# Will this change to a Trainium2 kernel pass its check?

The kernel runs 3 model parts in a row (whispd, granmoe, helium) on the 8 cores of one Trainium2 chip. It is written with Tile and Bass and kept as a source tree under src/, which a build step joins into one file. The check builds it, runs it in the instruction-level simulator with the race detector on, and compares the outputs with a reference. The source before the change passes.

## The change

~~~diff
--- a/src/granmoe/combine.py
+++ b/src/granmoe/combine.py
@@ -6,14 +6,16 @@
     wait(k, k.dve, ("moe.y", 1))
     k.dve.tensor_copy(out=t.part_m[:, 0:512], in_=k.ps[0][:, :]).then_inc(k.sem("moe.part"), 1)
     wait(k, k.act, ("moe.y", 2))
-    k.act.copy(out=t.part_m[:, 512:1024], in_=k.ps[1][:, :]).then_inc(k.sem("moe.part"), 1)
+    k.act.copy(out=t.part_m[:, 512:736], in_=k.ps[1][:, 0:224]).then_inc(k.sem("moe.part"), 1)
+    wait(k, k.dve, ("moe.y", 2))
+    k.dve.tensor_copy(out=t.part_m[:, 736:1024], in_=k.ps[1][:, 224:512]).then_inc(k.sem("moe.part"), 1)
 def scatter_helium(k):
-    wait(k, k.pool, ("moe.part", 2))
+    wait(k, k.pool, ("moe.part", 3))
     exchange.scatter(k, "x2_in", k.t.x2_in[:], k.t.part_m[1:49:2, :], "R (S i) c -> S (R i) c")
 def gather_helium(k):
     t = k.t
     exchange.landed(k, k.pe, "x2_in")
-    wait(k, k.pe, ("moe.part", 2))
+    wait(k, k.pe, ("moe.part", 3))
     for c in range(8):
         last = chain(k.pe, k.ps[2][:, 3 * c : 3 * c + 3], [(t.x2_in[:, c:1024:8], t.fold3[:])], opens=c == 0)
     last.then_inc(k.sem("x2.pe"), 1)
--- a/src/granmoe/experts.py
+++ b/src/granmoe/experts.py
@@ -51,13 +51,12 @@
     wait(k, k.pe, ("moe.hid_t", e + 1))
     if e == 0:
         residual(k)
-    for n in (0, 1):
-        for c in range(4):
-            if n == 0:
-                need(k, k.pe, index, f"wd{e}.{c}")
+    for c in range(4):
+        need(k, k.pe, index, f"wd{e}.{c}")
+        for n in (0, 1):
             last = chain(k.pe, k.ps[n][:, :], [(t.hidden_t[:, e % 2, c, :], getattr(t, f"wd{e}")[:, c, 512 * n : 512 * n + 512])])
-        if e == EXPERTS - 1:
-            last.then_inc(k.sem("moe.y"), 1)
+            if e == EXPERTS - 1 and c == 3:
+                last.then_inc(k.sem("moe.y"), 1)
 def emit(k, index):
     products(k, 0, ORDERS[0][:4], index)
     tokens.sums(k)
--- a/src/helium/attend.py
+++ b/src/helium/attend.py
@@ -11,7 +11,7 @@
     wait(k, k.pe, ("hel.dve", 5), ("hel.act", 4))
     chain(k.pe, k.ps[3][0:PAIRS, 0:B], [(flat(t.q_rot), t.k_new[:])], opens=True).then_inc(k.sem("hel.s"), 1)
     for b in range(B):
-        last = chain(k.pe, k.ps[2][:, b:PAIRS:32], [(t.keys_t[:, b, 0:E], t.q_rot[:, :, b])], opens=b == 0)
+        last = chain(k.pe, k.ps[2][:, b:PAIRS:32], [(t.keys_t[:, b, :], t.q_rot[:, :, b])], opens=b == 0)
     last.then_inc(k.sem("hel.pe"), 1)
     wait(k, k.dve, ("hel.s", 1))
     k.dve.scalar_tensor_tensor(out=t.newest[:], in0=k.ps[3][0:PAIRS, 0:B], scalar=1.0, in1=t.batch[:], op0=MUL, op1=MUL, accum_out=t.s_new[:]).then_inc(h, 1)
--- a/src/helium/cache.py
+++ b/src/helium/cache.py
@@ -31,5 +31,6 @@
     engine = k.act if n == 1 else k.dve
     wait(k, engine, ("cache.turned", n + 1), ("mlp.down", 2))
     copy = engine.copy if n == 1 else engine.tensor_copy
-    copy(out=t.keys_t[:, GROUP * n : GROUP * n + GROUP, 0:E], in_=bank[:, :].rearrange("e (b s) -> e b s", b=GROUP)).then_inc(k.sem("cache.copied" if n == 1 else "cache.copied_dve"), 1)
+    out = t.keys_t[:].rearrange("e b s -> e (b s)").rearrange("e (p i) -> e i p", i=24)[:, GROUP * n : GROUP * n + GROUP, :]
+    copy(out=out, in_=bank[:, :].rearrange("e (i p) -> e i p", i=GROUP)).then_inc(k.sem("cache.copied" if n == 1 else "cache.copied_dve"), 1)
 
--- a/src/helium/loads.py
+++ b/src/helium/loads.py
@@ -9,9 +9,10 @@
         rows += [(out[odd:128:2, :], src) for odd in (0, 1)]
     return rows
 def caches(k):
-    out = []
-    for name in ("k", "v"):
-        src, dst = k.ins[f"helium_{name}_past"].rearrange("b o s e -> s (b o) e"), getattr(k.t, name + "_cache")
+    t, out = k.t, []
+    for name, pattern in (("k", "b o s e -> (b o s) e"), ("v", "b o s e -> s (b o) e")):
+        src, dst = k.ins[f"helium_{name}_past"].rearrange(pattern), getattr(t, name + "_cache")
+        src = src.rearrange("(p i) e -> p i e", i=24) if name == "k" else src
         out += [Load(f"{name}_cache.{n}", dst[:, 8 * n : 8 * n + 8, :], src[:, 8 * n : 8 * n + 8, :], READ_OUT) for n in range(3)]
     return out
 def weights(k):
--- a/src/helium/plan.py
+++ b/src/helium/plan.py
@@ -9,7 +9,7 @@
     ("k_cache", [128, 24, 128], BF16),
     ("v_cache", [128, 24, 128], BF16),
     ("woh", [128, 16, 256], BF16),
-    ("keys_t", [128, 24, 130], BF16),
+    ("keys_t", [128, 24, 128], BF16),
     ("q_rot", [128, 2, 32], BF16),
     ("x2_in", [24, 1024], BF16),
     ("x2", [24, 1024], BF16),
--- a/src/pace.py
+++ b/src/pace.py
@@ -1,7 +1,7 @@
 from src.common.stream import RING
 STEPS = (
     ("wco.0", 6, ()),
-    ("wup.2", 8, (("kv.vals", 6),)),
+    ("wup.4", 8, (("kv.vals", 6),)),
     ("wd0.0", 8, (("cross.mix_t", 1),)),
     ("wd1.0", 8, (("mlp.part", 2),)),
     ("wd1.2", 8, (("hand.act", 1), ("hand.dve", 1))),
--- a/src/schedule.py
+++ b/src/schedule.py
@@ -90,8 +90,8 @@
         cross_kv.values_copied(k, i)
         if i == 2:
             out_proj.seed_x(k, index)
-        if i % 2:
-            cross_kv.piece(k, i // 2)
+        if i != 2:
+            cross_kv.piece(k, max(i - 2, 0))
         if i == 3:
             cross_q.seed(k)
             norms.other_gains(k)
@@ -155,7 +155,7 @@
     output.emit(k, index)
 def settle_whispd(k):
     within = exchange.WITHIN
-    exchange.left(k, k.pool, ("heads", within), *((f"kv.in{n}", 2 * exchange.ACROSS) for n in range(len(cross_kv.PIECES))), ("heads2", within), ("slices", within))
+    exchange.left(k, k.pool, ("heads", within), *((f"kv.in{n}", count) for n, count in enumerate(cross_kv.ARRIVED)), ("heads2", within), ("slices", within))
     exchange.left_by_some(k, "y0t", 2 * within, handover.READERS)
     exchange.left_by_some(k, "y0", 8, handover.READERS)
     exchange.left_by_some(k, "y0_rest", 8, handover.OTHERS)
--- a/src/whispd/cross_attn.py
+++ b/src/whispd/cross_attn.py
@@ -5,7 +5,7 @@
 from src.common.order import wait
 from src.common.transpose import turn
 from src.whispd.config import E, HEADS, ROWS, SCALE, TILES, WIDE
-from src.whispd.cross_kv import values
+from src.whispd.cross_kv import ARRIVED, values
 ROUNDS = 3
 ORDER = tuple((h, j) for h in range(HEADS) for j in range(ROUNDS))
 RING = 2
@@ -15,8 +15,8 @@
     bank = k.ps[2 + n % RING]
     if n < ORDER.index((0, j)) + 1:
         wait(k, k.pe, *(((("cq.act", 2), ("kv.keys", 8), ("consts.below", 12)), (("kv.keys", 12),), ())[j]))
-        for piece in ((), (0,), (1, 2))[j]:
-            exchange.landed(k, k.pe, f"kv.in{piece}", 2 * exchange.ACROSS)
+        if j:
+            exchange.landed(k, k.pe, f"kv.in{j - 1}", ARRIVED[j - 1])
     if n >= RING:
         wait(k, k.pe, ("cross.max", n - RING + 1))
     chain(k.pe, bank[0:ROWS, :].rearrange("q (i r) -> q i r", i=4), [(t.queries_c[:, h, :], t.keys_c[:, 4 * j : 4 * j + 4, h, :])], opens=True).then_inc(k.sem("cross.s"), 1)
--- a/src/whispd/cross_kv.py
+++ b/src/whispd/cross_kv.py
@@ -7,7 +7,8 @@
 from src.whispd.config import E, HEADS, WIDE
 from src.whispd.qkv import pair_and_third
 OWN = 6
-PIECES = ((0, 2), (2, 4), (4, 6))
+PIECES = ((0, 2, 0), (2, 4, 1), (4, 5, 1), (5, 6, 1))
+ARRIVED = [2 * exchange.ACROSS * sum(n == m for _, _, m in PIECES) for n in (0, 1)]
 KEYS = (6, 0, 6, 5, 6, 5)
 VALUES = (0, 2, 3, 2, 3, 2)
 def values(t, i):
@@ -44,10 +45,10 @@
     by_head = k.ps[VALUES[i]][:, 0:192].rearrange("r (h e) -> r h e", h=HEADS)
     k.act.copy(out=values(k.t, i)[:, :, 0:E], in_=by_head).then_inc(k.sem("kv.vals"), 1)
 def piece(k, n):
-    t, (lo, hi) = k.t, PIECES[n]
+    t, (lo, hi, count) = k.t, PIECES[n]
     wait(k, k.pool, ("kv.keys", 2 * hi), ("kv.vals", hi))
     flat = lambda ap: ap.rearrange("p i h e -> p (i h e)")
-    exchange.across_halves(k, f"kv.in{n}", [
+    exchange.across_halves(k, f"kv.in{count}", [
         (flat(t.keys_c[0:E, OWN + lo : OWN + hi]), flat(t.keys_c[0:E, lo:hi])),
         tuple(t.values_c[:, a + lo : a + hi].rearrange("p i w -> p (i w)") for a in (OWN, 0)),
     ])
--- a/src/whispd/mlp.py
+++ b/src/whispd/mlp.py
@@ -5,7 +5,7 @@
 from src.common.prenorm import ORDER, ready
 from src.common.stream import need
 from src.whispd.config import B_DOWN, B_UP, ROWS
-from src.whispd.cross_kv import PIECES
+from src.whispd.cross_kv import ARRIVED
 from src.whispd.out_proj import HALVES
 def seed(k):
     t = k.t
@@ -26,7 +26,7 @@
             last = chain(k.pe, _hidden(k, m), [(t.wup[:, c, 128 * m : 128 * m + 128], t.h_t[:, c, 0:96])])
         if m % 3 == 2:
             last.then_inc(k.sem("mlp.up"), 1)
-    exchange.left(k, k.act, *((f"kv.in{n}", 2 * exchange.ACROSS) for n in range(len(PIECES))))
+    exchange.left(k, k.act, *((f"kv.in{n}", count) for n, count in enumerate(ARRIVED)))
     for i in range(2):
         wait(k, k.act, ("mlp.up", i + 1))
         k.act.activation(out=t.hid_t[:, 3 * i : 3 * i + 3, :], in_=k.ps[4 + i][:, 0:288].rearrange("f (m q) -> f m q", m=3), func=FN.Gelu_apprx_tanh).then_inc(k.sem("mlp.act"), 1)
~~~

## Review

The diff shrinks keys_t from 130 to 128 columns in src/helium/plan.py and reorders the key cache by i and p. Which lines in src name keys_t, k_cache, part_m, kv.in, PIECES or moe.part, and so which readers and writers does each changed shape, order or count have?

~~~text
$ grep -rnE 'keys_t|k_cache|part_m|kv\.in|PIECES|moe\.part|moe\.y|across_halves|cache\.copied|cache\.turned' src
src/schedule.py:158:    exchange.left(k, k.pool, ("heads", within), *((f"kv.in{n}", 2 * exchange.ACROSS) for n in range(len(cross_kv.PIECES))), ("heads2", within), ("slices", within))
src/common/exchange.py:17:def across_halves(k, name, moves):
src/whispd/cross_attn.py:19:            exchange.landed(k, k.pe, f"kv.in{piece}", 2 * exchange.ACROSS)
src/whispd/cross_kv.py:10:PIECES = ((0, 2), (2, 4), (4, 6))
src/whispd/cross_kv.py:47:    t, (lo, hi) = k.t, PIECES[n]
src/whispd/cross_kv.py:50:    exchange.across_halves(k, f"kv.in{n}", [
src/whispd/mlp.py:8:from src.whispd.cross_kv import PIECES
src/whispd/mlp.py:29:    exchange.left(k, k.act, *((f"kv.in{n}", 2 * exchange.ACROSS) for n in range(len(PIECES))))
src/granmoe/experts.py:60:            last.then_inc(k.sem("moe.y"), 1)
src/granmoe/plan.py:21:    ("part_m", [128, 1024], BF16),
src/granmoe/combine.py:6:    wait(k, k.dve, ("moe.y", 1))
src/granmoe/combine.py:7:    k.dve.tensor_copy(out=t.part_m[:, 0:512], in_=k.ps[0][:, :]).then_inc(k.sem("moe.part"), 1)
src/granmoe/combine.py:8:    wait(k, k.act, ("moe.y", 2))
src/granmoe/combine.py:9:    k.act.copy(out=t.part_m[:, 512:1024], in_=k.ps[1][:, :]).then_inc(k.sem("moe.part"), 1)
src/granmoe/combine.py:11:    wait(k, k.pool, ("moe.part", 2))
src/granmoe/combine.py:12:    exchange.scatter(k, "x2_in", k.t.x2_in[:], k.t.part_m[1:49:2, :], "R (S i) c -> S (R i) c")
src/granmoe/combine.py:16:    wait(k, k.pe, ("moe.part", 2))
src/granmoe/combine.py:34:    exchange.scatter(k, "y1_in", k.t.y1_in[:], k.t.part_m[:], "R (S i) c -> S (R i) c")
src/helium/plan.py:9:    ("k_cache", [128, 24, 128], BF16),
src/helium/plan.py:12:    ("keys_t", [128, 24, 130], BF16),
src/helium/cache.py:29:    need(k, k.pe, index, f"k_cache.{n}")
src/helium/cache.py:30:    turn(k.pe, [(bank[:, E * i : E * i + E], t.k_cache[:, GROUP * n + i, :]) for i in range(GROUP)], t.ident).then_inc(k.sem("cache.turned"), 1)
src/helium/cache.py:32:    wait(k, engine, ("cache.turned", n + 1), ("mlp.down", 2))
src/helium/cache.py:34:    copy(out=t.keys_t[:, GROUP * n : GROUP * n + GROUP, 0:E], in_=bank[:, :].rearrange("e (b s) -> e b s", b=GROUP)).then_inc(k.sem("cache.copied" if n == 1 else "cache.copied_dve"), 1)
src/helium/attend.py:14:        last = chain(k.pe, k.ps[2][:, b:PAIRS:32], [(t.keys_t[:, b, 0:E], t.q_rot[:, :, b])], opens=b == 0)
src/helium/qkv.py:25:    wait(k, pe, ("cache.copied_dve", 1))
src/helium/qkv.py:37:    wait(k, pe, ("hel.dve", 3), ("rot.dve", 8), ("cache.copied_dve", 2), ("cache.copied", 1))
~~~

The first result gave keys_t as written at src/helium/cache.py:34 and read at attend.py:14, and part_m as sent twice, at combine.py:12 and 34. It did not show the body of across_halves, which src/common/exchange.py:17 defines. What do landed, left and across_halves count, and can two sends of one name be told apart?

~~~text
$ cat -n src/common/exchange.py | sed -n '1,75p'
1	from src.common import routes
2	LANDED = 16
3	EACH = 8
4	WITHIN = 4 * EACH
5	ACROSS = 16
6	ROOT = 0
7	def meet(k):
8	    k.pool.remote_sem_update_broadcast(k.sem("meet"), k.sem("meet.left"), replica_group_size=8)
9	def gather(k, name, out, src, pattern, **sizes):
10	    return k.pool.remote_dma_broadcast_einops(out, src, k.sem(name), k.sem(name + ".left"), repeat=pattern, sizes=sizes or None)
11	def scatter(k, name, out, src, pattern, **sizes):
12	    return k.pool.remote_dma_broadcast_einops(out, src, k.sem(name), k.sem(name + ".left"), rearrange=pattern, sizes=sizes or None)
13	def within_half(k, name, out_src):
14	    for arm, rank in routes.arms(k):
15	        for to in routes.by_distance(rank, range(routes.half(rank), 8, 2)):
16	            routes.send(k, arm, to, routes.engines(rank, to), *out_src(routes.group(rank), routes.group(to)), name)
17	def across_halves(k, name, moves):
18	    for arm, rank in routes.arms(k):
19	        for out, src in moves:
20	            routes.send(k, arm, rank ^ 1, routes.ALL, out, src, name)
21	def to_all(k, name, out_src_of_rank):
22	    for arm, rank in routes.arms(k):
23	        if move := out_src_of_rank(rank):
24	            for to in routes.by_distance(rank, range(8)):
25	                routes.send(k, arm, to, routes.engines(rank, to), *move, name)
26	def to_root(k, name, out_src_of_rank):
27	    for arm, rank in routes.arms(k):
28	        if move := out_src_of_rank(rank):
29	            routes.send(k, arm, ROOT, routes.engines(rank, ROOT), *move, name)
30	def landed(k, engine, name, count=LANDED):
31	    engine.wait_ge(k.sem(name), count)
32	def left(k, engine, *sends):
33	    for name, count in sends:
34	        engine.wait_ge(k.sem(name + ".left"), count)
35	def at_root(k, *arrivals):
36	    for _, rank in routes.arms(k):
37	        if rank == ROOT:
38	            for name, count in arrivals:
39	                landed(k, k.pool, name, count)
40	def out(k, name):
41	    k.pool.nop().then_inc(k.sem(f"out.{name}"), 1)
42	def left_by_some(k, name, count, ranks):
43	    for _, rank in routes.arms(k):
44	        if rank in ranks:
45	            left(k, k.pool, (name, count))
46	def blank_elsewhere(k, *tensors):
47	    for _, rank in routes.arms(k):
48	        for i, tensor in enumerate(tensors if rank != ROOT else ()):
49	            k.pool.wait_ge(k.sem("blank"), i)
50	            k.pool.memset(tensor[:], 0.0).then_inc(k.sem("blank"), 1)
51	            k.pool.wait_ge(k.sem("blank"), i + 1)
~~~

The answer from src/common/exchange.py: each across_halves move is one send that counts on the sem of its name, landed waits on name and left on name.left, so sends of one name are told apart by sum only. The diff calls piece for each i but 2, with max(i - 2, 0): which values does i take in src/schedule.py, so is piece 0 sent twice?

~~~text
$ cat -n src/schedule.py | sed -n '66,145p'
66	    cross_kv.lifted(k, 1)
67	    consts.below_keys(k, 6, 12)
68	    warm.spin(k, 6, bank=0)
69	    self_attn.rows(k)
70	    biases.values(k)
71	    self_attn.shift(k)
72	    warm.spin(k, 5, bank=0)
73	    self_attn.mix(k)
74	    cross_kv.product_keys(k, 1, index)
75	    warm.spin(k, 8, bank=3)
76	    self_attn.turned(k)
77	    cross_kv.keys_copied(k, 1)
78	    out_proj.gather(k, "heads", t.mix_t, t.mix_all, ("self.dve", 7))
79	    source_tiles(k, index)
80	    out_proj.project(k, "heads", index, "wo", t.mix_all)
81	def source_tiles(k, index):
82	    for i in range(1, 6):
83	        if i < 5:
84	            cross_kv.turned(k, i + 1, index)
85	            cross_kv.lifted(k, i + 1)
86	        if i > 1:
87	            cross_kv.product_keys(k, i, index)
88	            cross_kv.keys_copied(k, i)
89	        cross_kv.product_values(k, i, index)
90	        cross_kv.values_copied(k, i)
91	        if i == 2:
92	            out_proj.seed_x(k, index)
93	        if i % 2:
94	            cross_kv.piece(k, i // 2)
95	        if i == 3:
96	            cross_q.seed(k)
97	            norms.other_gains(k)
98	def cross_attention(k, index):
99	    t = k.t
100	    wait(k, k.pe, ("kv.keys", 12))
101	    warm.spin(k, 24, bank=6)
102	    norms.before_cross(k)
103	    cross_q.emit(k, index)
104	    warm.spin(k, 8, bank=6)
105	    cross_attn.emit(k, lambda: out_proj.seed_bias(k))
106	    cross_attn.finish(k)
107	    out_proj.gather(k, "heads2", t.mix_t2, t.mix_all2, ("cross.mix_t", 1))
108	    warm.spin(k, 34, bank=3)
109	    mlp.seed(k)
110	    granmoe_tokens.gain(k)
111	    consts.emit_folds(k)
112	    cache.rotation(k)
113	    out_proj.project(k, "heads2", index, "wco", t.mix_all2)
114	def feed_forward(k, index):
115	    warm.spin(k, NORM, bank=3)
116	    norms.before_mlp(k)
117	    tables.gelu(k)
118	    mlp.up(k, index)
119	    mlp.quarter(k)
120	    tables.logs(k)
121	    mlp.down(k, index)
122	    handover.scatter(k)
123	    fold.expert(k, 0, index)
124	    handover.emit(k)
125	    fold.expert(k, 1, index)
126	def granmoe(k, index):
127	    cache.zeros(k)
128	    exchange.blank_elsewhere(k, k.t.y0, k.t.y0_rest, k.t.y1, k.t.y2)
129	    granmoe_tokens.spread(k)
130	    granmoe_tokens.factor(k)
131	    tables.silu(k)
132	    handover.rows(k)
133	    experts.emit(k, index)
134	    combine.part(k)
135	def helium(k, index):
136	    tables.logs(k)
137	    combine.scatter_helium(k)
138	    cache.keys(k, 0, index)
139	    cache.keys(k, 1, index)
140	    combine.gather_helium(k)
141	    cache.keys(k, 2, index)
142	    warm.spin(k, 8, bank=4)
143	    helium_tokens.emit(k)
144	    combine.scattered(k)
145	    settle_whispd(k)
~~~

The answer from src/schedule.py:82-94: i runs from 1 to 5, so the pieces go out once each. New question from the cache.py hunk: group n used to write a third of keys_t, now strides over all of it, while lines 138-141 run groups 0 and 1 before gather_helium. Which banks, waits and bytes do the groups use in src/helium/cache.py?

~~~text
$ cat -n src/helium/cache.py | sed -n '1,36p'
1	from src.common.kinds import ADD, FREE, MUL
2	from src.common.order import wait
3	from src.common.stream import need
4	from src.common.transpose import turn
5	from src.helium.config import E
6	GROUP = 8
7	def zeros(k):
8	    wait(k, k.pool, ("mlp.down", 2))
9	    for i, (tensor, value) in enumerate(((k.t.q_rot, 0.0), (k.t.s_hi, 0.0), (k.t.s_lo, 0.0), (k.t.ones_all, 1.0))):
10	        wait(k, k.pool, ("cache.zero", i))
11	        k.pool.memset(tensor[:], value).then_inc(k.sem("cache.zero"), 1)
12	def rotation(k):
13	    t, dve, d = k.t, k.dve, k.sem("rot.dve")
14	    even, odd = slice(0, 127, 2), slice(1, 128, 2)
15	    wait(k, dve, ("vec.helium", 80))
16	    dve.tensor_copy(out=t.hel_gain[:], in_=t.hel_gain_in[:]).then_inc(d, 1)
17	    dve.tensor_reduce(out=t.turn_by[:, 0:1], in_=t.ident[:, even], axis=FREE, op=ADD).then_inc(d, 1)
18	    dve.tensor_copy(out=t.turn_by[:, 3:4], in_=t.cos_in[:]).then_inc(d, 1)
19	    dve.wait_ge(d, 3)
20	    dve.tensor_scalar(out=t.turn_by[:, 1:2], in0=t.turn_by[:, 0:1], scalar1=2.0, scalar2=-1.0, op0=MUL, op1=ADD).then_inc(d, 1)
21	    dve.wait_ge(d, 4)
22	    dve.tensor_tensor(out=t.turn_by[:, 2:3], in0=t.turn_by[:, 1:2], in1=t.sin_in[:], op=MUL).then_inc(d, 1)
23	    dve.tensor_scalar(out=t.turned_cos[:], in0=t.ident[:], scalar1=t.turn_by[:, 3:4], scalar2=None, op0=MUL).then_inc(d, 1)
24	    dve.wait_ge(d, 6)
25	    for out, src in ((even, odd), (odd, even)):
26	        dve.scalar_tensor_tensor(out=t.turn_all[:, out], in0=t.ident[:, src], scalar=t.turn_by[:, 2:3], in1=t.turned_cos[:, out], op0=MUL, op1=ADD).then_inc(d, 1)
27	def keys(k, n, index):
28	    t, bank = k.t, k.pb[5 + n]
29	    need(k, k.pe, index, f"k_cache.{n}")
30	    turn(k.pe, [(bank[:, E * i : E * i + E], t.k_cache[:, GROUP * n + i, :]) for i in range(GROUP)], t.ident).then_inc(k.sem("cache.turned"), 1)
31	    engine = k.act if n == 1 else k.dve
32	    wait(k, engine, ("cache.turned", n + 1), ("mlp.down", 2))
33	    copy = engine.copy if n == 1 else engine.tensor_copy
34	    copy(out=t.keys_t[:, GROUP * n : GROUP * n + GROUP, 0:E], in_=bank[:, :].rearrange("e (b s) -> e b s", b=GROUP)).then_inc(k.sem("cache.copied" if n == 1 else "cache.copied_dve"), 1)
~~~

Beside the group writes, the diff cuts keys_t from 130 to 128 columns in the list of src/helium/plan.py, which may move what lies behind it. Which lines of src list the tiles with their shapes, and which code places such a list at byte offsets?

~~~text
$ grep -rnE '^    \(".*\[[0-9A-Z_, *]+\], [A-Z0-9]+|[Aa]rena|TILES = |BESIDE|AFTER|offset' src
src/main.py:2:from src.common import arena
src/main.py:15:    slab, banks = arena.slab(nc)
src/common/arena.py:23:        tensor = nc.alloc_sbuf_tensor_at(name, list(shape), dtype, offset=FIRST + REGIONS[region][0] + at)
src/common/plan.py:1:from src.common.arena import lay
src/common/plan.py:4:    ("ident", [128, 128], BF16),
src/common/plan.py:5:    ("seat", [97, 96], BF16),
src/common/plan.py:6:    ("ones", [1, 192], BF16),
src/common/plan.py:7:    ("quarter", [1, 96], BF16),
src/common/plan.py:8:    ("mask", [96, 288], BF16),
src/common/plan.py:9:    ("mask_t", [96, 3, 96], BF16),
src/common/plan.py:10:    ("fold24", [96, 24], BF16),
src/common/plan.py:11:    ("fold16", [128, 16], BF16),
src/common/plan.py:12:    ("fold3", [24, 3], BF16),
src/common/plan.py:13:    ("batch", [64, 24], BF16),
src/common/plan.py:14:    ("ones_col", [128, 1], BF16),
src/common/plan.py:15:    ("strip", [24, 296], BF16),
src/common/context.py:2:from src.common import arena
src/common/context.py:8:        self.t = arena.place(nc, placings)
src/common/context.py:9:        self.ps, self.pb = arena.banks(psum)
src/whispd/config.py:4:TILES = 12
src/whispd/plan.py:2:from src.common.arena import lay
src/whispd/plan.py:5:    ("wq", [128, 6, 192], BF16),
src/whispd/plan.py:6:    ("wk", [128, 6, 192], BF16),
src/whispd/plan.py:7:    ("wv", [128, 6, 192], BF16),
src/whispd/plan.py:8:    ("mem", [128, 6, 768], BF16),
src/whispd/plan.py:9:    ("wck", [128, 6, 192], BF16),
src/whispd/plan.py:10:    ("wcv", [128, 6, 192], BF16),
src/whispd/plan.py:11:    ("wo", [128, 6, 768], BF16),
src/whispd/plan.py:12:    ("wcq", [128, 6, 192], BF16),
src/whispd/plan.py:13:    ("wco", [128, 6, 768], BF16),
src/whispd/plan.py:14:    ("wup", [128, 6, 768], BF16),
src/whispd/plan.py:15:    ("wdown", [128, 6, 768], BF16),
src/whispd/plan.py:18:    ("rows", [1, 3456], BF16),
src/whispd/plan.py:19:    ("gains_in", [128, 36], BF16),
src/whispd/plan.py:20:    ("gains", [128, 36], F32),
src/whispd/plan.py:21:    ("k_bias", [128, 2, 3], F32),
src/whispd/plan.py:22:    ("v_bias", [128, 2, 192], BF16),
src/whispd/plan.py:25:    ("x", [97, 2, 768], BF16),
src/whispd/plan.py:26:    ("xn", [96, 2, 768], BF16),
src/whispd/plan.py:27:    ("h_t", [128, 6, 192], BF16),
(133 lines in all)
~~~

The answers: cache.py uses banks 5 + n and waits on cache.turned and mlp.down 2; the second result points to src/common/arena.py:23 for placement, though its 40 lines left out most of the lists. Does lay stack tiles in order, so that 24 times 2 fewer BF16 columns move what follows keys_t, and which regions may share bytes?

~~~text
$ cat -n src/common/arena.py | sed -n '1,60p'
1	import math
2	from types import SimpleNamespace
3	from concourse import mybir
4	from src.common.kinds import BF16, F32, width
5	FIRST, END = 16512, 229344
6	REGIONS = {}
7	_at = 0
8	for _name, _size in (("stream", 59904), ("experts", 98304), ("consts", 11904), ("state", 42720)):
9	    REGIONS[_name] = (_at, _size)
10	    _at += _size
11	assert FIRST + _at <= END, FIRST + _at
12	def lay(region, start, rows):
13	    out, at = [], start
14	    for name, shape, dtype in rows:
15	        size = math.prod(shape[1:]) * width(dtype)
16	        out.append((name, shape, dtype, region, at))
17	        at += -(-size // 32) * 32
18	    assert at <= REGIONS[region][1], (region, start, at)
19	    return out, at
20	def place(nc, placings):
21	    t = SimpleNamespace()
22	    for name, shape, dtype, region, at in placings:
23	        tensor = nc.alloc_sbuf_tensor_at(name, list(shape), dtype, offset=FIRST + REGIONS[region][0] + at)
24	        setattr(t, name, tensor)
25	    return t
26	def banks(psum):
27	    wide = psum[:, :].bitcast(BF16)
28	    f32 = [psum[:, 512 * b : 512 * (b + 1)] for b in range(8)]
29	    b16 = [wide[:, 1024 * b : 1024 * (b + 1)] for b in range(8)]
30	    return f32, b16
31	def slab(nc):
32	    return (
33	        nc.sbuf_tensor("slab", [128, END - FIRST], mybir.dt.uint8),
34	        nc.psum_tensor("banks", [128, 8 * 512], F32),
35	    )
~~~

A hazard from the cache.py hunk, that group 0 now writes a third of the columns spread over the whole of keys_t while a tile on its last third still lives, needs the tile order and region of src/helium/plan.py, the file of the diff. Which region holds keys_t, which tiles lie before and after it, and is there a gap of bytes between them?

~~~text
$ cat -n src/helium/plan.py | sed -n '1,70p'
1	from src.common.arena import lay
2	from src.common.kinds import BF16, F32
3	from src.granmoe import plan as before
4	from src.whispd import plan as whispd
5	STREAM, _ = lay("stream", 0, [
6	    ("wq_h", [128, 16, 256], BF16),
7	    ("wk_h", [128, 16, 128], BF16),
8	    ("wv_h", [128, 16, 128], BF16),
9	    ("k_cache", [128, 24, 128], BF16),
10	    ("v_cache", [128, 24, 128], BF16),
11	    ("woh", [128, 16, 256], BF16),
12	    ("keys_t", [128, 24, 130], BF16),
13	    ("q_rot", [128, 2, 32], BF16),
14	    ("x2_in", [24, 1024], BF16),
15	    ("x2", [24, 1024], BF16),
16	    ("x2_t", [128, 8, 24], BF16),
17	    ("mix_ht", [128, 2, 24], BF16),
18	    ("mix_hall", [128, 16, 24], BF16),
19	    ("y_t", [128, 2, 24], BF16),
20	    ("y_own", [24, 256], BF16),
21	    ("y2", [24, 8, 256], BF16),
22	])
23	CONSTS, _ = lay("consts", before.CONSTS_END, [
24	    ("hel_gain_in", [128, 16], BF16),
25	    ("hel_gain", [128, 16], F32),
26	    ("cos_in", [128, 1], BF16),
27	    ("sin_in", [128, 1], BF16),
28	    ("turn_by", [128, 4], F32),
29	    ("turned_cos", [128, 128], BF16),
30	    ("turn_all", [128, 128], BF16),
31	])
32	LOW, LOW_END = lay("state", before.LOW_END, [
33	    ("h_h", [128, 16, 24], BF16),
34	    ("x2_own_t", [128, 24], BF16),
35	    ("squares", [128, 192], BF16),
36	    ("hel_rstd", [128, 24], F32),
37	    ("qk_t", [128, 72], BF16),
38	    ("v_t", [128, 24], BF16),
39	    ("v_new", [24, 128], BF16),
40	    ("k_new", [128, 24], BF16),
41	    ("s_hi", [128, 2, 32], BF16),
42	    ("s_lo", [128, 2, 32], BF16),
43	    ("s_new", [64, 1], F32),
44	    ("hel_max", [64, 1], F32),
45	    ("hel_sum", [64, 1], F32),
46	    ("weights", [64, 129], F32),
47	    ("shares", [64, 129], BF16),
48	    ("shares_t", [128, 24, 2], BF16),
49	    ("newest", [64, 24], BF16),
50	    ("newest_t", [24, 24, 2], BF16),
51	    ("ones_all", [128, 128], BF16),
52	])
53	assert LOW_END <= whispd.AT["keys_c"]
54	PLACES = STREAM + CONSTS + LOW
~~~

Those lines give keys_t from 36864 (16 times 256 times 2, 16 times 128 times 2 twice, 24 times 128 times 2 twice, 8192) to 43008, was 43104; later tiles move 96 bytes down. Whether it crosses other lists stays open. Now src/pace.py of the diff: what does a step gate?

~~~text
$ cat -n src/pace.py | sed -n '1,60p'
1	from src.common.stream import RING
2	STEPS = (
3	    ("wco.0", 6, ()),
4	    ("wup.2", 8, (("kv.vals", 6),)),
5	    ("wd0.0", 8, (("cross.mix_t", 1),)),
6	    ("wd1.0", 8, (("mlp.part", 2),)),
7	    ("wd1.2", 8, (("hand.act", 1), ("hand.dve", 1))),
8	)
9	EVEN = ("wd0.0", 6)
10	def set(loads):
11	    steps, ahead, even = {name: (n, after) for name, n, after in STEPS}, loads[0].ahead, RING
12	    for load in loads:
13	        ahead, after = steps.pop(load.name, (ahead, ()))
14	        even = EVEN[1] if load.name == EVEN[0] else even
15	        load.ahead, load.even, load.after = ahead, min(ahead, even), (*after, *load.after)
16	    assert not steps, steps
~~~

Two engines now write interleaved columns of keys_t, group 1 by k.act and groups 0 and 2 by k.dve, with no wait between them in cache.py:27-34. Does the race detector compare exact bytes or only the outer bounds of strided patterns? Which lines of lib/concourse treat races and overlaps?

~~~text
$ grep -rnE '[Rr]ace.?[Dd]etect|def .*overlap|detect_race|bounding' lib/concourse
(library or docs, not printed)
~~~

The src/pace.py lines show a step giving ahead to the loads from its name on and after to that load; the lib result named race_detector.pyi without the comparison. Which lists does lay put in the stream region that keys_t and wup lie in, and what acts on ahead, after, READ_OUT and a routes send?

~~~text
$ grep -rnE 'lay\(|\.after|\.ahead|\.even|READ_OUT|def (send|need|chain|turn|residual|left_over)|remote_dma|remote_sem|pool_queue|max_|ring|start=|stop=' src
src/pace.py:11:    steps, ahead, even = {name: (n, after) for name, n, after in STEPS}, loads[0].ahead, RING
src/pace.py:15:        load.ahead, load.even, load.after = ahead, min(ahead, even), (*after, *load.after)
src/common/transpose.py:1:def turn(pe, blocks, ident):
src/common/warm.py:3:        k.pe.matmul(k.ps[bank][:, 0:128], lhsT=k.t.ident[:], rhs=k.t.ident[:], start=True, stop=True, skip_group_check=True)
src/common/arena.py:12:def lay(region, start, rows):
src/common/stream.py:4:        self.name, self.dst, self.src, self.after, self.ahead, self.even = name, dst, src, after, ahead, ahead
src/common/stream.py:11:        if load.even < load.ahead:
src/common/stream.py:12:            before = i - load.even
src/common/stream.py:14:        for name, count in load.after:
src/common/stream.py:16:        for before in sorted({i - load.ahead, i - RING}):
src/common/stream.py:26:def need(k, engine, index, name):
src/common/routes.py:14:def send(k, arm, to, mask, out, src, name):
src/common/routes.py:17:    k.pool.remote_dma(
src/common/routes.py:18:        out_ap=out, in_ap=src, remote_sem=k.sem(name), local_sem=k.sem(name + ".left"),
src/common/plan.py:3:PLACES, END = lay("consts", 0, [
src/common/matmul.py:1:def chain(pe, out, pairs, opens=False):
src/common/matmul.py:4:        last = pe.matmul(out, lhsT=lhs_t, rhs=rhs, start=opens and i == 0, stop=i == len(pairs) - 1, skip_group_check=True)
src/common/exchange.py:8:    k.pool.remote_sem_update_broadcast(k.sem("meet"), k.sem("meet.left"), replica_group_size=8)
src/common/exchange.py:10:    return k.pool.remote_dma_broadcast_einops(out, src, k.sem(name), k.sem(name + ".left"), repeat=pattern, sizes=sizes or None)
src/common/exchange.py:12:    return k.pool.remote_dma_broadcast_einops(out, src, k.sem(name), k.sem(name + ".left"), rearrange=pattern, sizes=sizes or None)
src/common/softmax.py:4:def max_row(pe, out, negated, ident):
src/common/softmax.py:6:    return pe.matmul(out, lhsT=negated, rhs=ident[0:rows, 0:rows], start=True, stop=True, skip_group_check=True)
src/common/prenorm.py:55:def residual(k, name, tile, gain, bias, bank, out):
src/whispd/cross_attn.py:29:def max_row(k, h):
src/whispd/cross_attn.py:33:    softmax.max_row(k.pe, src, t.neg[:, h : h + 1], t.ident).then_inc(k.sem("cross.r"), 1)
src/whispd/cross_attn.py:43:        last = k.pe.matmul(bank[:, i * 96 : i * 96 + 96], lhsT=t.keys_c[:, 4 * j + i, h, :], rhs=t.queries_c[:, h, :], start=i == 0, stop=True, skip_group_check=True)
src/whispd/cross_attn.py:65:    max_row(k, 0)
src/whispd/cross_attn.py:73:    max_row(k, 1)
src/whispd/cross_attn.py:81:    max_row(k, 2)
src/whispd/cross_kv.py:15:def turned(k, i, index):
src/whispd/plan.py:4:STREAM, _ = lay("stream", 0, [
src/whispd/plan.py:17:CONSTS, CONSTS_END = lay("consts", shared.END, [
src/whispd/plan.py:24:STATE, STATE_END = lay("state", 0, [
src/whispd/plan.py:52:OVER_X, _ = lay("state", AT["x"], [("probs_c", [128, 3, 12, 96], BF16)])
src/whispd/plan.py:53:OVER_PROBS, _ = lay("state", AT["x"], [("quarter_x", [96, 768], F32)])
src/whispd/plan.py:54:OVER_KEYS, _ = lay("state", AT["keys_c"], [
src/whispd/plan.py:58:OWN, OVER_END = lay("state", AT["keys_c"] + 7680, [("own", [24, 768], BF16)])
src/whispd/plan.py:61:OVER_MEM, _ = lay("state", AT["mem_t"] + 1536, [("y0_rest", [64, 768], BF16)])
src/whispd/self_attn.py:31:        last = softmax.max_row(pe, ps[5][E : E + 1, h * 96 : h * 96 + 96], t.neg[:, h : h + 1], t.ident)
src/whispd/self_attn.py:61:def turned(k):
(71 lines in all)
~~~

Those lines show one whispd lay in stream, chain setting start from opens and i == 0, and src/common/stream.py:11-16 acting on ahead and after; the 71 lines were cut before granmoe, and routes.py:17 shows one remote_dma per send. Does another list lie in stream, what does a load wait on, and where are wup loads and READ_OUT defined?

~~~text
$ grep -rnE 'lay\("stream|READ_OUT =|\bload\.|\bRING\b|wait_ge\(k\.sem\(f|before in|before = |"wup|wup\.|wup\{|residual\(k\)|\.wup\[|spread\(|part_m\[|kv\.vals' src
src/pace.py:1:from src.common.stream import RING
src/pace.py:4:    ("wup.2", 8, (("kv.vals", 6),)),
src/pace.py:11:    steps, ahead, even = {name: (n, after) for name, n, after in STEPS}, loads[0].ahead, RING
src/pace.py:13:        ahead, after = steps.pop(load.name, (ahead, ()))
src/pace.py:14:        even = EVEN[1] if load.name == EVEN[0] else even
src/pace.py:15:        load.ahead, load.even, load.after = ahead, min(ahead, even), (*after, *load.after)
src/schedule.py:16:    index = {load.name: i for i, load in enumerate(every)}
src/schedule.py:129:    granmoe_tokens.spread(k)
src/schedule.py:153:    output.residual(k)
src/common/stream.py:1:RING = 8
src/common/stream.py:3:    def __init__(self, name, dst, src, after=(), ahead=RING):
src/common/stream.py:6:    return k.sem(f"stream.{i % RING}")
src/common/stream.py:8:    engine.wait_ge(slot(k, i), 16 * (i // RING + 1))
src/common/stream.py:11:        if load.even < load.ahead:
src/common/stream.py:12:            before = i - load.even
src/common/stream.py:13:            k.sp.wait_op(slot(k, before), _even_only(k, 16 * (before // RING + 1)), "sem-ge")
src/common/stream.py:14:        for name, count in load.after:
src/common/stream.py:16:        for before in sorted({i - load.ahead, i - RING}):
src/common/stream.py:19:        k.sp.dma_start(out=load.dst, in_=load.src).then_inc(slot(k, i), 16)
src/whispd/cross_attn.py:11:RING = 2
src/whispd/cross_attn.py:15:    bank = k.ps[2 + n % RING]
src/whispd/cross_attn.py:20:    if n >= RING:
src/whispd/cross_attn.py:21:        wait(k, k.pe, ("cross.max", n - RING + 1))
src/whispd/cross_attn.py:40:    wait(k, k.pe, ("cross.exp", u - 1) if u >= 2 else ("kv.vals", 6))
src/whispd/cross_kv.py:37:    wait(k, k.pe, ("kv.vals", max(i - 1, 0)), ("kv.mem_t", i + 1))
src/whispd/cross_kv.py:45:    k.act.copy(out=values(k.t, i)[:, :, 0:E], in_=by_head).then_inc(k.sem("kv.vals"), 1)
src/whispd/cross_kv.py:48:    wait(k, k.pool, ("kv.keys", 2 * hi), ("kv.vals", hi))
src/whispd/mlp.py:21:        need(k, k.pe, index, f"wup.{i}")
src/whispd/mlp.py:26:            last = chain(k.pe, _hidden(k, m), [(t.wup[:, c, 128 * m : 128 * m + 128], t.h_t[:, c, 0:96])])
src/whispd/plan.py:4:STREAM, _ = lay("stream", 0, [
src/whispd/plan.py:14:    ("wup", [128, 6, 768], BF16),
src/whispd/loads.py:43:        *_rows(k, "wup", "w_up", 6),
src/whispd/norms.py:31:    wait(k, k.pe, ("kv.vals", 6))
src/granmoe/tokens.py:15:def spread(k):
src/granmoe/experts.py:43:def residual(k):
src/granmoe/experts.py:53:        residual(k)
src/granmoe/combine.py:7:    k.dve.tensor_copy(out=t.part_m[:, 0:512], in_=k.ps[0][:, :]).then_inc(k.sem("moe.part"), 1)
src/granmoe/combine.py:9:    k.act.copy(out=t.part_m[:, 512:1024], in_=k.ps[1][:, :]).then_inc(k.sem("moe.part"), 1)
src/granmoe/combine.py:12:    exchange.scatter(k, "x2_in", k.t.x2_in[:], k.t.part_m[1:49:2, :], "R (S i) c -> S (R i) c")
src/granmoe/combine.py:34:    exchange.scatter(k, "y1_in", k.t.y1_in[:], k.t.part_m[:], "R (S i) c -> S (R i) c")
(43 lines in all)
~~~

The interleaved keys_t writes by k.act and k.dve remain unanswered: the earlier lib result named race_detector.pyi but not how it compares two accesses. Do the stub or its callers state whether a strided pattern is held as exact byte runs or as one range from first to last byte?

~~~text
$ grep -rnE '[Ss]trid|exact|byte|[Rr]ange|interval|overlap|element' lib/concourse/race_detector.pyi
(library or docs, not printed)
~~~

No second stream list and no READ_OUT definition was printed, in a result cut at 40 of 43 lines. The stub did not settle strides, but one line treats some unordered pairs, reads included, as conflicts whatever bytes they touch, likely two engines in one PSUM bank. Does the check report the split reads of ps[1] by k.act and k.dve as a race?

## Verdict

1. src/granmoe/combine.py: before, k.dve read ps[0] and k.act read ps[1]. After, k.act reads ps[1][:, 0:224] and k.dve reads ps[1][:, 224:512]. arena.py:26-30 makes ps[1] one bank of 512 F32 columns. Both engines wait on moe.y 2 and neither waits for the other. A line of race_detector.pyi counts certain unordered pairs even when both read and share no byte; likely this is two engines in one PSUM bank. This risk weighs most and likely fires.
2. part_m: the written columns are disjoint, and moe.part 3 needs all three copies. Closed.
3. experts.py: ps[0] and ps[1] are separate banks, start is opens and i == 0 (matmul.py:4), and moe.y keeps its order. The body of residual was not read.
4. kv.in: i runs 1 to 5 (schedule.py:82), so pieces 0 to 3 go once each. Two moves of 16 give 32 for kv.in0 and 96 for kv.in1, which landed and left await in full. Closed.
5. keys_t: row p times 24 plus i matches the load. qkv.py:37 awaits all three copies. Each copy awaits mlp.down 2. Columns of the groups are disjoint; whether the detector keeps strides exactly is open.
6. Tiles behind keys_t move 96 bytes down; a third stream list, beside those of whispd and helium, is likely absent, but the listing was cut. Open, small.
7. pace.py: wup.2 loses the kv.vals wait; wup is one of several tiles in the whispd stream list. Loads between wup.2 and wup.4 were not read.

Forecast: data race.

## The check

~~~text
tile_stack_whispd_granmoe_helium.py: 47 modules, 1739 lines
E   concourse.bass_interp.WorkerRaceCondition: Worker process crashed during simulation: 1 (exit code 1), 2 (exit code 1), 3 (exit code 1), 4 (exit code 1), 5 (exit code 1), 6 (exit code 1), 7 (exit code 1), 8 (exit code 1)
E   Worker 1 raised bass_rust.PsumBankConflict: PSUM bank conflict (core 0): DVE READ(banks) and the earlier Activation READ(banks) both use PSUM bank 1, partitions 0-31, and nothing orders them: the earlier instruction is Activation instruction #83 and engine DVE is only synchronized with Activation instructions through #82. Two engines may not access one 2048-byte PSUM bank within the same 32-partition quadrant at the same time, reads included and whether or not their bytes overlap (here partitions 0-127 on Activation and 0-127 on DVE): the bank is one single-ported RAM per partition and the hardware does not arbitrate. On trn2 the NEFF runs to completion and NRT reports TRAINIUM_NC_ERROR_TYPE_PSUM_COLLISION (NRT_EXEC_COMPLETED_WITH_ERR, code 1004), a colliding read can return corrupted data and a colliding Activation or DVE write is mostly dropped; measured for every pairing of a PE write, an Activation read or write and a DVE read or write in one block, clean across quadrants and across banks. Order the two with a semaphore wait, or put them on different banks. (neuron-cc's sched
E   Prior Instruction I-27092 : ACT TensorCopy wait:S[moe.y]>=2 out=[dt.bfloat16@timed_kernel/part_m_175_set+512:[[1024, 128], [1, 224]]] in=[dt.float32@banks_set+512:[[4096, 128], [1, 224]]]  update:S[moe.part]++1 layer=timed_kernel
E   Current Instruction I-27094 : DVE TensorCopy wait:S[moe.y]>=2 out=[dt.bfloat16@timed_kernel/part_m_175_set+736:[[1024, 128], [1, 288]]] in=[dt.float32@banks_set+736:[[4096, 128], [1, 288]]]  update:S[moe.part]++1 layer=timed_kernel
E   Prior READ AP: PhysicalAccessPattern(ap=[[4096, 128], [1, 224]], offset=512, dtype=dt.float32, dynamic_ap_info=None, memref='banks', memsetref='banks_set', shape_register=None, bass_ap=None)
E   Current READ AP: PhysicalAccessPattern(ap=[[4096, 128], [1, 288]], offset=736, dtype=dt.float32, dynamic_ap_info=None, memref='banks', memsetref='banks_set', shape_register=None, bass_ap=None)
E   Prior Instruction Traceback:
E     File "test_sim_stack_whispd_granmoe_helium.py", line 1161, in test_tile_stack_whispd_granmoe_helium
E       _rtest()
E     File "test_sim_stack_whispd_granmoe_helium.py", line 867, in test_tile_stack_whispd_granmoe_helium
E       _ret = tile_stack_whispd_granmoe_helium_kernel(tc, ins, outs)
E     File "src/main.py:24, in tile_stack_whispd_granmoe_helium_kernel
E       schedule__emit(k)
E     File "src/schedule.py:19, in schedule__emit
E       schedule__granmoe(k, index)
E     File "src/schedule.py:134, in schedule__granmoe
E       granmoe_combine__part(k)
E     File "src/granmoe/combine.py:9, in granmoe_combine__part
E       k.act.copy(out=t.part_m[:, 512:736], in_=k.ps[1][:, 0:224]).then_inc(k.sem("moe.part"), 1)
E   Current Instruction Traceback:
E     File "test_sim_stack_whispd_granmoe_helium.py", line 1161, in test_tile_stack_whispd_granmoe_helium
E       _rtest()
E     File "test_sim_stack_whispd_granmoe_helium.py", line 867, in test_tile_stack_whispd_granmoe_helium
E       _ret = tile_stack_whispd_granmoe_helium_kernel(tc, ins, outs)
E     File "src/main.py:24, in tile_stack_whispd_granmoe_helium_kernel
E       schedule__emit(k)
E     File "src/schedule.py:19, in schedule__emit
E       schedule__granmoe(k, index)
E     File "src/schedule.py:134, in schedule__granmoe
E       granmoe_combine__part(k)
E     File "src/granmoe/combine.py:11, in granmoe_combine__part
E       k.dve.tensor_copy(out=t.part_m[:, 736:1024], in_=k.ps[1][:, 224:512]).then_inc(k.sem("moe.part"), 1)
E   (The other workers' errors are in this exception's `raised`, and on stderr.)
1 failed
~~~

## Finding the cause

The check stopped on a PSUM bank conflict: DVE and Activation both read bank 1 in src/granmoe/combine.py, with nothing ordering them, reads included. Which lines of the changed combine.py follow those copies, and would a wait of k.dve on moe.part 2 be met by the first two copies alone?

~~~text
$ cat -n src/granmoe/combine.py | sed -n '1,50p'
1	from src.common import exchange
2	from src.common.matmul import chain
3	from src.common.order import wait
4	def part(k):
5	    t = k.t
6	    wait(k, k.dve, ("moe.y", 1))
7	    k.dve.tensor_copy(out=t.part_m[:, 0:512], in_=k.ps[0][:, :]).then_inc(k.sem("moe.part"), 1)
8	    wait(k, k.act, ("moe.y", 2))
9	    k.act.copy(out=t.part_m[:, 512:736], in_=k.ps[1][:, 0:224]).then_inc(k.sem("moe.part"), 1)
10	    wait(k, k.dve, ("moe.y", 2))
11	    k.dve.tensor_copy(out=t.part_m[:, 736:1024], in_=k.ps[1][:, 224:512]).then_inc(k.sem("moe.part"), 1)
12	def scatter_helium(k):
13	    wait(k, k.pool, ("moe.part", 3))
14	    exchange.scatter(k, "x2_in", k.t.x2_in[:], k.t.part_m[1:49:2, :], "R (S i) c -> S (R i) c")
15	def gather_helium(k):
16	    t = k.t
17	    exchange.landed(k, k.pe, "x2_in")
18	    wait(k, k.pe, ("moe.part", 3))
19	    for c in range(8):
20	        last = chain(k.pe, k.ps[2][:, 3 * c : 3 * c + 3], [(t.x2_in[:, c:1024:8], t.fold3[:])], opens=c == 0)
21	    last.then_inc(k.sem("x2.pe"), 1)
22	    wait(k, k.dve, ("x2.pe", 1))
23	    k.dve.tensor_copy(out=t.x2_own_t[:], in_=k.ps[2][:, 0:24]).then_inc(k.sem("x2.dve"), 1)
24	    wait(k, k.pool, ("x2.dve", 1))
25	    exchange.gather(k, "x2t", t.x2_t[:], t.x2_own_t[:], "R p x -> S p R x")
26	    for n in (0, 1):
27	        chain(k.pe, k.ps[n][0:3, :], [(t.fold3[:], t.x2_in[:, 512 * n : 512 * n + 512])], opens=True).then_inc(k.sem("x2.pe"), 1)
28	    wait(k, k.act, ("x2.pe", 2))
29	    k.act.copy(out=t.x2_own[:, 0:512], in_=k.ps[0][0:3, :]).then_inc(k.sem("x2.act"), 1)
30	    wait(k, k.dve, ("x2.pe", 3))
31	    k.dve.tensor_copy(out=t.x2_own[:, 512:1024], in_=k.ps[1][0:3, :]).then_inc(k.sem("x2.dve"), 1)
32	    wait(k, k.pool, ("x2.act", 1), ("x2.dve", 2))
33	    exchange.gather(k, "x2", t.x2[:], t.x2_own[:], "R i c -> S (R i) c")
34	def scattered(k):
35	    exchange.landed(k, k.pool, "x2t")
36	    exchange.scatter(k, "y1_in", k.t.y1_in[:], k.t.part_m[:], "R (S i) c -> S (R i) c")
37	def output(k):
38	    t = k.t
39	    exchange.landed(k, k.pe, "y1_in")
40	    wait(k, k.pe, ("x2.act", 1), ("x2.dve", 2))
41	    for n in (0, 1):
42	        chain(k.pe, k.ps[n][0:16, :], [(t.fold16[:], t.y1_in[:, 512 * n : 512 * n + 512])], opens=True).then_inc(k.sem("y1.pe"), 1)
43	    for n in (0, 1):
44	        wait(k, k.act, ("y1.pe", n + 1))
45	        k.act.copy(out=t.y1_own[:, 512 * n : 512 * n + 512], in_=k.ps[n][0:16, :]).then_inc(k.sem("y1.act"), 1)
46	    wait(k, k.pool, ("y1.act", 2))
47	    exchange.to_root(k, "y1", lambda rank: (t.y1[16 * rank : 16 * rank + 16], t.y1_own[:]))
~~~

A new wait on moe.part needs the whole list of its users after the change. Which lines of src count or await moe.part and moe.y, and which lines define the wait helper of src/common/order.py that combine.py uses?

~~~text
$ grep -rnE 'moe\.part|moe\.y|def wait|def sem' src
src/common/order.py:1:def wait(k, engine, *conditions):
src/common/context.py:11:    def sem(self, name):
src/granmoe/experts.py:59:                last.then_inc(k.sem("moe.y"), 1)
src/granmoe/combine.py:6:    wait(k, k.dve, ("moe.y", 1))
src/granmoe/combine.py:7:    k.dve.tensor_copy(out=t.part_m[:, 0:512], in_=k.ps[0][:, :]).then_inc(k.sem("moe.part"), 1)
src/granmoe/combine.py:8:    wait(k, k.act, ("moe.y", 2))
src/granmoe/combine.py:9:    k.act.copy(out=t.part_m[:, 512:736], in_=k.ps[1][:, 0:224]).then_inc(k.sem("moe.part"), 1)
src/granmoe/combine.py:10:    wait(k, k.dve, ("moe.y", 2))
src/granmoe/combine.py:11:    k.dve.tensor_copy(out=t.part_m[:, 736:1024], in_=k.ps[1][:, 224:512]).then_inc(k.sem("moe.part"), 1)
src/granmoe/combine.py:13:    wait(k, k.pool, ("moe.part", 3))
src/granmoe/combine.py:18:    wait(k, k.pe, ("moe.part", 3))
~~~

The answer: moe.part has three increments, at combine.py:7, 9 and 11, and waits at 13 and 18, so a k.dve wait on 2 placed before line 11 needs both other copies. The wait body in order.py was not read. Does ordering the second k.dve read behind the k.act read let the rest of the run pass?

The message names bank 1, read by the Activation copy at combine.py:9 (columns 0 to 224) and by the DVE copy at combine.py:11 (columns 224 to 512). Both wait for moe.y to reach 2, which PE raises at experts.py:59, and neither waits for the other. A PSUM bank may not be read by two engines at once in one 32-partition quadrant, even on separate bytes. Before the change, k.dve read ps[0] and k.act read ps[1] whole, so each bank had one reader. The added k.dve copy with its wait on moe.y set it off. A wait of k.dve on moe.part 2 places line 11 behind lines 7 and 9; the third increment lies behind that wait, so it cannot meet it.

~~~diff
--- a/src/granmoe/combine.py
+++ b/src/granmoe/combine.py
@@ -7,7 +7,7 @@
     k.dve.tensor_copy(out=t.part_m[:, 0:512], in_=k.ps[0][:, :]).then_inc(k.sem("moe.part"), 1)
     wait(k, k.act, ("moe.y", 2))
     k.act.copy(out=t.part_m[:, 512:736], in_=k.ps[1][:, 0:224]).then_inc(k.sem("moe.part"), 1)
-    wait(k, k.dve, ("moe.y", 2))
+    wait(k, k.dve, ("moe.part", 2))
     k.dve.tensor_copy(out=t.part_m[:, 736:1024], in_=k.ps[1][:, 224:512]).then_inc(k.sem("moe.part"), 1)
 def scatter_helium(k):
     wait(k, k.pool, ("moe.part", 3))
~~~

The bank conflict on ps[1] should go away, because DVE reads it after Activation has finished, and the split of the copy stays. The rest of the change likely passes; the remaining doubt is the strided keys_t writes by two engines, whose treatment was not read.

~~~text
tile_stack_whispd_granmoe_helium.py: 47 modules, 1739 lines
Relative error of output 0 in the simulator: 4.685e-03
Relative error of output 1 in the simulator: 5.387e-03
Relative error of output 2 in the simulator: 6.384e-03
1 passed
~~~

## Why

In src/granmoe/combine.py the change splits the copy of ps[1] into part_m: k.act reads columns 0 to 224 and k.dve reads columns 224 to 512. In the first run both reads waited for moe.y to reach 2, and neither waited for the other. That run stopped with PsumBankConflict on PSUM bank 1, naming these two reads with nothing ordering them. The try replaced one line, the second k.dve wait, with a wait for moe.part to reach 2, which takes the increments of both earlier copies; that run passed with the rest of the change in place, so the runs isolate this cause. To carry away: in part, unordered reads of separate columns of ps[1] by k.act and k.dve failed, while one reader for each of ps[0] and ps[1], as before the change, and two readers of ps[1] ordered through moe.part both held.

Read before the verdict: src/common/exchange.py:1-75, src/schedule.py:66-145, src/helium/cache.py:1-36, src/common/arena.py:1-60, src/helium/plan.py:1-70, src/pace.py:1-60.
